# Will this change to a Trainium2 kernel pass its check?

The kernel runs 3 model parts in a row (qwen306, citri, f5) on the 8 cores of one Trainium2 chip. It is written with Tile and Bass and kept as a source tree under src/, which a build step joins into one file. The check builds it, runs it in the instruction-level simulator with the race detector on, and compares the outputs with a reference. The source before the change passes.

## The change

~~~diff
--- a/src/citri/taps.py
+++ b/src/citri/taps.py
@@ -27,14 +27,14 @@
         nc.vector.tensor_copy(w[n + "_bf"], w[n])
     w["squeezed"] = const(f"squeezed{b}", [SQ + 1, 1], BF16)
     nc.vector.memset(w["squeezed"], 1.0)
-def matrices(ctx, b):
-    g, w, n = ctx.nc.gpsimd, ctx.kept[f"citri{b}"], 6
-    w["diag"] = ctx.sb(f"taps_diag{b}", [P, TAPS * KD, P], BF16, plan.DIAG + 7680 * b)
+PIECES = 5
+def matrix(ctx, b, i):
+    w, n = ctx.kept[f"citri{b}"], TAPS * KD // PIECES
+    if i == 0:
+        w["diag"] = ctx.sb(f"taps_diag{b}", [P, TAPS * KD, P], BF16, plan.DIAG + 7680 * b)
     ident = ctx.kept["ident"].unsqueeze(1).to_broadcast([P, n, P])
-    def build(i):
-        taps = w["taps"][:, i : i + n].unsqueeze(2).to_broadcast([P, n, P])
-        return lambda: g.tensor_tensor(w["diag"][:, i : i + n, :], ident, taps, ALU.mult)
-    return [build(i) for i in range(0, TAPS * KD, n)]
+    taps = w["taps"][:, n * i : n * i + n].unsqueeze(2).to_broadcast([P, n, P])
+    ctx.nc.gpsimd.tensor_tensor(w["diag"][:, n * i : n * i + n, :], ident, taps, ALU.mult)
 def biases(ctx, b):
     nc, const, w = ctx.nc, ctx.arena.const, ctx.kept[f"citri{b}"]
     up = [ctx.stream.take(f"cup{b}_{j}") for j in range(3)]
--- a/src/qwen/attention.py
+++ b/src/qwen/attention.py
@@ -63,6 +63,6 @@
             exchange.scatter(self.ctx, self.recv[h], send)
     def steps(self, fill):
         stages = [(2, self.normalize), (0, self.scores), (0, self.shift), (1, self.exponents), (2, self.turn)]
-        stages += [(2, self.evacuate), (3, self.mix), (3, self.store)]
+        stages += [(3, self.evacuate), (5, self.store), (4, self.mix)]
         return pipeline.Pipeline(HEADS * TT, stages, fill)
 
--- a/src/qwen/config.py
+++ b/src/qwen/config.py
@@ -6,5 +6,4 @@
 FRONT, CITRI, HALO = 48, 80, 4
 SPLIT = 384
 OWN = FRONT + CITRI + 2 * HALO
-XCOLS = T + HALO
 
--- a/src/qwen/load.py
+++ b/src/qwen/load.py
@@ -1,4 +1,4 @@
-from src.common.base import ALU, BF16, P
+from src.common.base import ALU, BF16, F32, P
 from src.common.vectors import Columns
 from src.qwen import plan
 from src.qwen.config import HD, KD, TT
@@ -11,11 +11,13 @@
     kept["x"] = []
     for i in range(2):
         tile_of_x(ctx, i, nc.scalar)
-    w = ctx.sb("wqkv", [P, KD, 512], BF16, plan.WQKV)
-    for name, lo, hi in (("q", 0, 256), ("k", 256, 384), ("v", 384, 512)):
-        src = ins[f"qwen306_w_{name}"][:, :].rearrange("(k p) n -> p k n", p=P)
-        nc.sync.dma_start(out=w[:, :, lo:hi], in_=src)
-    kept["vec"] = Columns(ctx, "qwen", ["qwen306_g_a", "qwen306_g_m"], plan.PROB, nc.gpsimd)
+    w = ctx.sb("wqkv", [P, KD * 512], BF16, plan.WQKV)
+    for name, lo, cols in (("q", 0, 256), ("k", 256, 128), ("v", 384, 128)):
+        src = ins[f"qwen306_w_{name}"][:, :].rearrange("(p k) n -> p (k n)", p=P)
+        nc.sync.dma_start(out=w[:, KD * lo : KD * (lo + cols)], in_=src)
+    g_a = ctx.sb("g_a_in", [P, KD], BF16, plan.PROB)
+    nc.gpsimd.dma_start(out=g_a, in_=ins["qwen306_g_a"][:].rearrange("(p k) -> p k", p=P))
+    kept["vec"] = Columns(ctx, "qwen", ["qwen306_g_m"], plan.PROB + 32, nc.gpsimd)
     raw = ctx.sb("trig_raw", [P, 2, TT, HD // 2], BF16, plan.RAW)
     gains = ctx.sb("trig_gain", [P, 2, HD], BF16, plan.RAW + 2048)
     for i, name in enumerate(("qn", "kn")):
@@ -26,11 +28,15 @@
         tile_of_x(ctx, i, nc.sync)
     cos = ctx.sb("cos", [P, TT, 3, HD], BF16, plan.TABLES)
     sin = ctx.sb("sin", [P, TT, 3, HD], BF16, plan.TABLES + 6144)
-    kept.update(wqkv=w, trig_raw=raw, trig_gain=gains, cos=cos, sin=sin)
+    kept.update(wqkv=w, g_a_in=g_a, trig_raw=raw, trig_gain=gains, cos=cos, sin=sin)
 def gain_rows(ctx):
-    w, g = ctx.kept["wqkv"], ctx.kept["vec"]["qwen306_g_a"]
-    for k in range(KD):
-        ctx.nc.vector.tensor_scalar(w[:, k, :], w[:, k, :], g[:, k : k + 1], None, ALU.mult)
+    nc, w, const = ctx.nc, ctx.kept["wqkv"], ctx.arena.const
+    g = const("g_a", [P, KD], F32)
+    nc.vector.tensor_copy(g, ctx.kept["g_a_in"])
+    parts = [w[:, KD * lo : KD * hi].rearrange("p (k n) -> p k n", k=KD) for lo, hi in ((0, 256), (256, 384), (384, 512))]
+    for part in parts:
+        nc.vector.tensor_tensor(part, part, g.unsqueeze(2).to_broadcast(list(part.shape)), ALU.mult)
+    ctx.kept["w_qkv"] = parts
 def tables(ctx, tiles):
     raw, gains, cos, sin = (ctx.kept[n] for n in ("trig_raw", "trig_gain", "cos", "sin"))
     half, n_tiles = HD // 2, tiles.stop - tiles.start
--- a/src/qwen/plan.py
+++ b/src/qwen/plan.py
@@ -4,6 +4,7 @@
 TABLES = WQKV + 8192
 RAW = TABLES + 2 * 6144
 XT = WORK
+OWN_ROWS = XT
 QKT = XT + 16512
 VALS = QKT + 6144
 MIXS = VALS + 2048
--- a/src/qwen/qkv.py
+++ b/src/qwen/qkv.py
@@ -1,13 +1,12 @@
 from src.common import norms, pipeline, turn
 from src.common.base import ACT, ALU, AX, BF16, F32, P, ds
 from src.qwen import plan
-from src.qwen.config import CITRI, EPS, FRONT, HALO, HD, KD, OWN, SCALE, SPLIT, T, TT, XCOLS
+from src.qwen.config import CITRI, EPS, FRONT, HALO, HD, KD, OWN, SCALE, SPLIT, T, TT
 LO, HI = slice(0, HD // 2), slice(HD // 2, HD)
 class Qkv:
     def __init__(self, ctx):
-        self.ctx, nc = ctx, ctx.nc
-        self.xT = ctx.sb("xT", [P, KD, XCOLS + 4], BF16, plan.XT)
-        nc.gpsimd.memset(self.xT[:, :, T:], 0.0)
+        self.ctx = ctx
+        self.xT = ctx.sb("xT", [P, KD, T], BF16, plan.XT)
         self.qkT = ctx.sb("qkT", [P, 3, T], BF16, plan.QKT)
         self.vals = ctx.sb("vals", [P, TT, HD], BF16, plan.VALS)
         self.small = ctx.sb("qk_small", [P, TT, 12], F32, plan.SMALL)
@@ -15,7 +14,7 @@
     def turn_x(self, i):
         t = self.banks["x", i] = self.ctx.bank(f"xturn{i}", [P, KD, P], BF16, i % 2)
         x = self.ctx.kept["x"][i]
-        turn.blocks(self.ctx, t, [x[:, P * k : P * k + P] for k in range(KD)])
+        turn.blocks(self.ctx, t, [x[:, k::KD] for k in range(KD)])
     def evacuate_x(self, i):
         turn.split(self.ctx, self.xT[:, :, P * i : P * i + P], self.banks.pop(("x", i)), 4)
     def square_x(self, i):
@@ -28,9 +27,9 @@
         norms.rsqrt_by_pow(self.ctx, s[:, 3:4], s[:, 1:2])
     def matmuls(self, i):
         ps = self.banks["qkv", i] = self.ctx.bank(f"qkv{i}", [P, 4 * HD], F32, 2 + i % 2)
-        w = self.ctx.kept["wqkv"]
-        for k in range(KD):
-            self.ctx.nc.tensor.matmul(ps, self.xT[:, k, P * i : P * i + P], w[:, k, :], start=k == 0, stop=k == KD - 1)
+        for cols, w in zip((slice(0, 256), slice(256, 384), slice(384, 512)), self.ctx.kept["w_qkv"]):
+            for k in range(KD):
+                self.ctx.nc.tensor.matmul(ps[:, cols], self.xT[:, k, P * i : P * i + P], w[:, k, :], start=k == 0, stop=k == KD - 1)
     def copy_out(self, i):
         nc, ps = self.ctx.nc, self.banks.pop(("qkv", i))
         at = plan.TEMP + (i % plan.TEMP_BUFS) * plan.TEMP_BUF
@@ -70,14 +69,25 @@
         stages = [(4, self.scale), (0, self.turn_x), (1, self.matmuls), (4, self.turn_qk), (2, self.copy_out)]
         stages += [(0, self.evacuate_x), (0, self.square_x), (1, self.x_factor), (2, self.sums)]
         stages += [(2, self.qk_factors), (2, self.rope), (5, self.evacuate_qk)]
-        self.ctx.kept.update(qkT=self.qkT, vals=self.vals, xT=self.xT)
+        self.ctx.kept.update(qkT=self.qkT, vals=self.vals)
         pipeline.run(TT, stages, fill)
+def load_own(ctx):
+    nc, x, me, rows = ctx.nc, ctx.ins["qwen306_x"], ctx.kept["pid_sync"], []
+    for i, (first, n) in enumerate(((me * FRONT, FRONT), (me * CITRI + SPLIT - HALO, CITRI + HALO), (me % 7 * CITRI + SPLIT + CITRI, HALO))):
+        at = plan.OWN_ROWS + 2048 * min(i, 1)
+        if i < 2:
+            tile = ctx.sb(f"x_own{i}", [FRONT, KD * P] if i == 0 else [CITRI + 2 * HALO, KD * P], BF16, at)
+            rows.append(tile)
+        part = tile[:n] if i < 2 else tile[CITRI + HALO :]
+        nc.sync.dma_start(out=part, in_=x[ds(first, n), :])
+    ctx.kept["x_own"] = rows
 def keep_own(ctx):
-    g, xT, me = ctx.nc.gpsimd, ctx.kept["xT"], ctx.kept["pid"]
-    own = ctx.sb("xres", [P, KD, OWN], BF16, plan.XRES)
-    g.tensor_copy(own[:, :, :FRONT], xT[:, :, ds(me * FRONT, FRONT)])
-    g.tensor_copy(own[:, :, FRONT:], xT[:, :, ds(me * CITRI + (SPLIT - HALO), CITRI + 2 * HALO)])
-    left = own[:, :, FRONT : FRONT + HALO]
-    g.tensor_scalar(left, left, ctx.kept["not_first"], None, ALU.mult)
+    nc, own = ctx.nc, ctx.sb("xres", [P, KD, OWN], BF16, plan.XRES)
+    for b, (cols, rows) in enumerate(zip((slice(0, FRONT), slice(FRONT, OWN)), ctx.kept["x_own"])):
+        t = ctx.bank(f"own_turned{b}", [P, KD, rows.shape[0]], BF16, 4 + b)
+        turn.blocks(ctx, t, [rows[:, P * k : P * k + P] for k in range(KD)])
+        nc.scalar.copy(own[:, :, cols], t)
+    for cols, flag in ((slice(FRONT, FRONT + HALO), "not_first"), (slice(OWN - HALO, OWN), "not_last")):
+        nc.vector.tensor_scalar(own[:, :, cols], own[:, :, cols], ctx.kept[flag], None, ALU.mult)
     ctx.kept["xres"] = own
 
--- a/src/schedule.py
+++ b/src/schedule.py
@@ -24,35 +24,38 @@
     arena.close()
 def start(ctx):
     kept = ctx.kept
+    kept["pid_sync"] = ctx.nc.sync.partition_id()
     kept["to_first"] = exchange.ToFirst(ctx)
     consts.first(ctx)
     load.start(ctx)
     consts.build(ctx)
     act.use(ctx, act.EXP)
-    ctx.stream.add(oproj.loads(ctx) + mod.loads(ctx) + mlp.loads(ctx))
+    hidden = mlp.loads(ctx)
+    ctx.stream.add(oproj.loads(ctx) + hidden[:2] + mod.loads(ctx) + hidden[2:])
     ctx.stream.add(citri_ffn.loads(ctx, 0) + citri_ffn.loads(ctx, 1) + prepare.loads(ctx))
     ctx.stream.add(f5_oproj.loads(ctx) + f5_ffn.loads(ctx))
     for b in range(2):
         taps.load(ctx, b)
     mod.load(ctx)
     ctx.stream.start(8)
+    load.gain_rows(ctx)
     kept["vec"].turn(7)
-    load.gain_rows(ctx)
     load.tables(ctx, slice(0, 4))
     consts.flags(ctx)
 def qwen(ctx):
     heads, att = qkv.Qkv(ctx), attention.Attention(ctx)
-    vectors = [lambda: taps.vectors(ctx, 0), lambda: taps.vectors(ctx, 1), lambda: mod.vectors(ctx), lambda: mod.condition(ctx)]
-    steps = att.steps(spread(vectors, 9, 2))
+    steps = att.steps({})
     heads.run(merge({0: [lambda: load.tables(ctx, slice(4, 8))]}, spread([steps.step] * 4, 9)))
-    qkv.keep_own(ctx)
+    qkv.load_own(ctx)
     ctx.stream.start(RING_SLOTS)
     steps.run()
+    qkv.keep_own(ctx)
     prepare.load(ctx)
     oproj.run(ctx, att.recv)
-    build = taps.matrices(ctx, 0) + taps.matrices(ctx, 1)
-    late = {1: [lambda: mod.run(ctx)], 20: [lambda: prepare.widen(ctx)], 22: [lambda: mod.columns(ctx)]}
-    mlp.Mlp(ctx).run(merge(spread(build, 3), late), {1: [lambda: prepare.tables(ctx)]})
+    vectors = [lambda: taps.vectors(ctx, 0), lambda: taps.vectors(ctx, 1), lambda: mod.vectors(ctx), lambda: mod.condition(ctx)]
+    build = [lambda i=i, b=b: taps.matrix(ctx, b, i) for b in range(2) for i in range(taps.PIECES)]
+    late = {5: [lambda: mod.run(ctx)], 20: [lambda: prepare.widen(ctx)], 22: [lambda: mod.columns(ctx)]}
+    mlp.Mlp(ctx).run(merge(spread(vectors, 1), late, spread(build, 7)), {1: [lambda: prepare.tables(ctx)]})
 def citri(ctx):
     def first_wait():
         for work in taps.biases(ctx, 1):
~~~

## Review

The diff puts OWN_ROWS at plan.XT and g_a_in at plan.PROB, and shrinks xT. This look asks where the plan constants of src/qwen lie and which tiles of src/qwen are placed at them.

~~~text
$ grep -rnE 'plan\.[A-Z]|^[A-Z_0-9, ]+ = .*' src/qwen
src/qwen/config.py:1:T, D, HD, FF = 1024, 1024, 128, 3072
src/qwen/config.py:2:KD, TT, FT = D // 128, T // 128, FF // 128
src/qwen/config.py:3:HEADS = 2
src/qwen/config.py:4:EPS = 1e-6
src/qwen/config.py:5:SCALE = 0.088388348
src/qwen/config.py:6:FRONT, CITRI, HALO = 48, 80, 4
src/qwen/config.py:7:SPLIT = 384
src/qwen/config.py:8:OWN = FRONT + CITRI + 2 * HALO
src/qwen/config.py:9:XCOLS = T + HALO
src/qwen/output.py:7:    for b, (name, col, n, at, row) in enumerate((("front", 0, FRONT, plan.Y0F, 0), ("citri", FRONT + HALO, CITRI, plan.Y0C, SPLIT))):
src/qwen/mlp.py:6:GROUPS = ((6, 7, 0), (1, 2, 3), (4, 5))
src/qwen/mlp.py:13:        self.hid = ctx.sb("hid", [P, FT, OWN], BF16, plan.HID)
src/qwen/mlp.py:27:        rstd, at = self.ctx.kept["rstd_m"], plan.GATE + plan.GATE_BUF * (m % 4)
src/qwen/mlp.py:31:        act = self.act[m] = self.ctx.sb(f"act{m}", [P, OWN], F32, plan.GATE + plan.GATE_BUF * (m % 4) + 1088)
src/qwen/mlp.py:51:        self.ctx.kept["y0T"] = self.ctx.sb("y0T", [P, KD, OWN], BF16, plan.Y0)
src/qwen/plan.py:2:XIN = LATE
src/qwen/plan.py:3:WQKV = XIN + 8 * 2048
src/qwen/plan.py:4:TABLES = WQKV + 8192
src/qwen/plan.py:5:RAW = TABLES + 2 * 6144
src/qwen/plan.py:6:XT = WORK
src/qwen/plan.py:7:QKT = XT + 16512
src/qwen/plan.py:8:VALS = QKT + 6144
src/qwen/plan.py:9:MIXS = VALS + 2048
src/qwen/plan.py:10:MIXR = MIXS + 4352
src/qwen/plan.py:11:XRES = MIXR + 4352
src/qwen/plan.py:12:TEMP = XRES + 2176
src/qwen/plan.py:13:TEMP_BUF, TEMP_BUFS = 4 * 768, 3
src/qwen/plan.py:14:SMALL = TEMP + TEMP_BUFS * TEMP_BUF
src/qwen/plan.py:15:PROB = SMALL + 1536
src/qwen/plan.py:16:PROB_BUFS = 3
src/qwen/plan.py:17:PT = PROB + PROB_BUFS * 2048
src/qwen/plan.py:18:PT_BUFS = 3
src/qwen/plan.py:19:END = PT + PT_BUFS * 2048
src/qwen/plan.py:20:X1 = QKT
src/qwen/plan.py:21:XG = X1 + 4352
src/qwen/plan.py:22:SQ = TEMP
src/qwen/plan.py:23:HID = SQ + 2176
src/qwen/plan.py:24:RSTD = HID + 6528
src/qwen/plan.py:25:GATE = RSTD + 544 + 32
src/qwen/plan.py:26:GATE_BUF = 3 * 544
(70 lines in all)
~~~

XT starts at WORK with 16512 bytes before QKT, and OWN_ROWS would reuse it; GATE buffers rotate every four chunks. schedule.py in the diff moves the tap vectors, mod.vectors and mod.condition into the MLP and changes the stream order in start. Which steps of mlp.py take stream slots, run fill and store tiles?

~~~text
$ cat -n src/qwen/mlp.py | sed -n '1,60p'
1	from src.common import pipeline
2	from src.common.base import ACT, ALU, BF16, F32, P
3	from src.common.stream import column_blocks, row_blocks
4	from src.qwen import oproj, plan
5	from src.qwen.config import FT, KD, OWN
6	GROUPS = ((6, 7, 0), (1, 2, 3), (4, 5))
7	def loads(ctx):
8	    gate, up = (column_blocks(f"q{n}", ctx.ins[f"qwen306_w_{n}"], 512) for n in ("gate", "up"))
9	    return [x for pair in zip(gate, up) for x in pair] + row_blocks("qdown", ctx.ins["qwen306_w_down"], 4)
10	class Mlp:
11	    def __init__(self, ctx):
12	        self.ctx, self.banks, self.both, self.act = ctx, {}, {}, {}
13	        self.hid = ctx.sb("hid", [P, FT, OWN], BF16, plan.HID)
14	    def matmuls(self, m):
15	        nc, xg, stream, j = self.ctx.nc, self.ctx.kept["xg"], self.ctx.stream, m // 4
16	        ps = self.banks[m] = self.ctx.bank(f"gate_up{m}", [P, 2, OWN], F32, 4 + m % 4)
17	        cols = slice(P * (m % 4), P * (m % 4) + P)
18	        for i, w in enumerate((stream.take(f"qgate{j}"), stream.take(f"qup{j}"))):
19	            for k in range(KD):
20	                nc.tensor.matmul(ps[:, i, :], w[:, k, cols], xg[:, k, :], start=k == 0, stop=k == KD - 1)
21	        if m == 0:
22	            oproj.factor(self.ctx)
23	        if m % 4 == 3:
24	            stream.done(f"qgate{j}")
25	            stream.done(f"qup{j}")
26	    def scale(self, m):
27	        rstd, at = self.ctx.kept["rstd_m"], plan.GATE + plan.GATE_BUF * (m % 4)
28	        both = self.both[m] = self.ctx.sb(f"gate_up_n{m}", [P, 2, OWN], F32, at)
29	        self.ctx.nc.vector.tensor_tensor(both, self.banks.pop(m), rstd.unsqueeze(1).to_broadcast([P, 2, OWN]), ALU.mult)
30	    def activate(self, m):
31	        act = self.act[m] = self.ctx.sb(f"act{m}", [P, OWN], F32, plan.GATE + plan.GATE_BUF * (m % 4) + 1088)
32	        self.ctx.nc.scalar.activation(act, self.both[m][:, 0, :], ACT.Silu)
33	    def multiply(self, m):
34	        self.ctx.nc.vector.tensor_tensor(self.hid[:, m, :], self.act.pop(m), self.both.pop(m)[:, 1, :], ALU.mult)
35	    def down(self, b):
36	        nc, down = self.ctx.nc, [self.ctx.stream.take(f"qdown{j}") for j in range(FT // 4)]
37	        ps = self.banks[b] = self.ctx.bank(f"down{b}", [P, len(GROUPS[b]), OWN], F32, b)
38	        for i, n in enumerate(GROUPS[b]):
39	            for m in range(FT):
40	                lhs = down[m // 4][:, m % 4, P * n : P * n + P]
41	                nc.tensor.matmul(ps[:, i, :], lhs, self.hid[:, m, :], start=m == 0, stop=m == FT - 1)
42	    def add(self, b):
43	        tiles, ps, kept = GROUPS[b], self.banks.pop(b), self.ctx.kept
44	        cuts = [i for i in range(len(tiles)) if i == 0 or tiles[i] != tiles[i - 1] + 1] + [len(tiles)]
45	        for i, j in zip(cuts, cuts[1:]):
46	            sl = slice(tiles[i], tiles[i] + j - i)
47	            self.ctx.nc.vector.tensor_tensor(kept["y0T"][:, sl], ps[:, i:j], kept["x1"][:, sl], ALU.add)
48	    def run(self, fill, fill_down):
49	        stages = [(0, self.matmuls), (1, self.scale), (1, self.activate), (2, self.multiply)]
50	        pipeline.run(FT, stages, fill)
51	        self.ctx.kept["y0T"] = self.ctx.sb("y0T", [P, KD, OWN], BF16, plan.Y0)
52	        pipeline.run(len(GROUPS), [(0, self.down), (1, self.add)], fill_down)
53	        for j in range(FT // 4):
54	            self.ctx.stream.done(f"qdown{j}")
~~~

Those lines show stream takes of gate and up blocks per four chunks, done at the fourth, and fill run by pipeline.run. Hazards: stream order against mod weights, OWN_ROWS and PROB overlays, two x_own writers, transposes in banks 4 and 5. How does src/common/stream.py hand out and free slots?

~~~text
$ cat -n src/common/stream.py | sed -n '1,70p'
1	from src.common.arena import RING, RING_SLOT, RING_SLOTS
2	from src.common.base import BF16
3	class Stream:
4	    def __init__(self, ctx):
5	        self.ctx, self.loads, self.next, self.tiles, self.open, self.slots = ctx, [], 0, {}, [], RING_SLOTS
6	    def add(self, loads):
7	        self.loads += loads
8	    def start(self, slots=None):
9	        self.slots = slots or self.slots
10	        while self.next < len(self.loads) and len(self.open) < self.slots:
11	            key, shape, parts = self.loads[self.next]
12	            at = RING + RING_SLOT * (self.next % RING_SLOTS)
13	            tile = self.ctx.sb(f"w_{key}", shape, BF16, at)
14	            for src, cols in parts:
15	                self.ctx.nc.sync.dma_start(out=tile if cols is None else tile[:, :, cols], in_=src)
16	            self.tiles[key] = tile
17	            self.open.append(key)
18	            self.next += 1
19	    def take(self, key):
20	        return self.tiles[key]
21	    def done(self, key):
22	        assert self.open[0] == key, (self.open[0], key)
23	        self.open.pop(0)
24	        self.start()
25	def row_blocks(key, weight, rows):
26	    src = weight[:, :].rearrange("(k p) n -> p k n", p=128)
27	    count, cols = src.shape[1] // rows, src.shape[2]
28	    return [(f"{key}{j}", [128, rows, cols], [(src[:, rows * j : rows * j + rows, :], None)]) for j in range(count)]
29	def column_blocks(key, weight, width):
30	    src = weight[:, :].rearrange("(k p) n -> p k n", p=128)
31	    rows, count = src.shape[1], src.shape[2] // width
32	    return [(f"{key}{j}", [128, rows, width], [(src[:, :, width * j : width * j + width], None)]) for j in range(count)]
~~~

The stream file answers slots once printed; the other half of that hazard is which blocks mod takes, since the diff moves mod.run from fill step 1 to 5 and mod.loads behind two hidden blocks. What do mod.loads, vectors, condition and run take and free?

~~~text
$ cat -n src/f5/mod.py | sed -n '1,80p'
1	from src.common import exchange
2	from src.common.base import ACT, ALU, BF16, F32, P
3	from src.common.stream import row_blocks
4	from src.common.vectors import Columns
5	from src.f5 import plan
6	from src.f5.config import KD
7	NAMES = ("cond", "b_mod", "b_q", "b_k", "b_v", "b_o", "b_up", "b_down")
8	def load(ctx):
9	    ctx.kept["f5_cols"] = Columns(ctx, "f5", [f"f5_{n}" for n in NAMES], plan.ROWS)
10	def vectors(ctx):
11	    cols = ctx.kept["f5_cols"]
12	    cols.turn(7)
13	    ctx.kept["f5"] = {n: cols[f"f5_{n}"] for n in NAMES}
14	def loads(ctx):
15	    return row_blocks("mod", ctx.ins["f5_w_mod"], 4)
16	def condition(ctx):
17	    nc, cond, const = ctx.nc, ctx.kept["f5"]["cond"], ctx.arena.const
18	    t = const("silu_t", [P, KD], F32)
19	    nc.scalar.activation(t, cond, ACT.Tanh, scale=0.5)
20	    nc.vector.tensor_scalar(t, t, 0.5, 0.5, ALU.mult, ALU.add)
21	    silu = const("silu", [P, KD], BF16)
22	    nc.vector.tensor_tensor(silu, t, cond, ALU.mult)
23	    ctx.kept["silu"] = silu
24	def run(ctx):
25	    nc, vec, const, silu = ctx.nc, ctx.kept["f5"], ctx.arena.const, ctx.kept["silu"]
26	    ps = ctx.bank("mod_own", [P, 6], F32, 7)
27	    w = [ctx.stream.take(f"mod{j}") for j in range(2)]
28	    for m in range(6):
29	        for k in range(KD):
30	            lhs = w[k // 4][:, k % 4, P * m : P * m + P]
31	            nc.tensor.matmul(ps[:, m : m + 1], lhs, silu[:, k : k + 1], start=k == 0, stop=k == KD - 1)
32	    for j in range(2):
33	        ctx.stream.done(f"mod{j}")
34	    mine = const("mod_mine", [P, 6], F32)
35	    nc.vector.tensor_tensor(mine, ps, vec["b_mod"], ALU.add)
36	    every = ctx.kept["mod_every"] = const("mod_every", [P, 8, 6], F32)
37	    exchange.gather(ctx, every, mine)
38	def columns(ctx):
39	    flat = ctx.kept["mod_every"].rearrange("p r m -> p (r m)")
40	    mod = ctx.kept["mod"] = [flat[:, 8 * j : 8 * j + 8] for j in range(6)]
41	    for j in (1, 4):
42	        ctx.nc.vector.tensor_scalar(mod[j], mod[j], 1.0, None, ALU.add)
~~~

Stream.done pops in order, and mod.run takes mod0 and mod1, frees them, and uses bank 7, which mlp.py line 16 gives gate_up3; both questions are answered. Which spread, merge and pipeline lines fix where fills sit against matmuls and scale, and which lines in src/common use turn or a bank?

~~~text
$ grep -rnE 'def (run|spread|merge|step|turn|blocks|bank|sb|const|next|split)\b|fill|\.bank\(|\.turn\(|RING_SLOTS|partition_id|kept\["pid|not_last|not_first' src/common
src/common/turn.py:1:def blocks(ctx, out, parts):
src/common/turn.py:11:def split(ctx, out, in_, on_dve):
src/common/warm.py:5:    out = ctx.bank(f"warm{ctx.kept['warmed']}", [P, 4, P], F32, bank)
src/common/base.py:11:    def sb(self, name, shape, dtype, at):
src/common/base.py:13:    def bank(self, name, shape, dtype, bank):
src/common/base.py:14:        return self.arena.bank(name, shape, dtype, bank)
src/common/arena.py:4:RING_SLOT, RING_SLOTS = 8192, 13
src/common/arena.py:7:CONST = RING + RING_SLOT * RING_SLOTS
src/common/arena.py:28:    def sb(self, name, shape, dtype, at):
src/common/arena.py:31:    def const(self, name, shape, dtype):
src/common/arena.py:36:    def bank(self, name, shape, dtype, bank):
src/common/stream.py:1:from src.common.arena import RING, RING_SLOT, RING_SLOTS
src/common/stream.py:5:        self.ctx, self.loads, self.next, self.tiles, self.open, self.slots = ctx, [], 0, {}, [], RING_SLOTS
src/common/stream.py:12:            at = RING + RING_SLOT * (self.next % RING_SLOTS)
src/common/consts.py:20:    ctx.kept["pid"] = nc.gpsimd.partition_id()
src/common/consts.py:25:    for i, name in enumerate(("not_first", "not_last")):
src/common/consts.py:27:        nc.gpsimd.tensor_copy(ctx.kept[name], table[:, ds(ctx.kept["pid"] + 8 * i, 1)])
src/common/vectors.py:17:    def turn(self, bank):
src/common/vectors.py:19:        turned = self.ctx.bank(self.name + "_turned", [P, n], BF16, bank)
src/common/pipeline.py:2:    def __init__(self, count, stages, fill=None):
src/common/pipeline.py:3:        self.count, self.stages, self.fill, self.next = count, stages, fill or {}, 0
src/common/pipeline.py:5:    def step(self):
src/common/pipeline.py:10:            for other in self.fill.get(self.next, ()):
src/common/pipeline.py:13:    def run(self):
src/common/pipeline.py:16:def run(count, stages, fill=None):
src/common/pipeline.py:17:    Pipeline(count, stages, fill).run()
src/common/pipeline.py:18:def spread(work, first, step=1, each=1):
src/common/pipeline.py:20:def merge(*fills):
src/common/pipeline.py:22:    for fill in fills:
src/common/pipeline.py:23:        for step, work in fill.items():
~~~

The grep covers spread, merge and the bank lines of src/common. The diff also puts taps.vectors and taps.matrix into the MLP, so the tap side needs its own lines: which bank and which tiles do vectors and load of src/citri/taps.py use?

~~~text
$ cat -n src/citri/taps.py | sed -n '1,60p'
1	from src.citri import plan
2	from src.citri.config import FT, KD, SQ, TAPS
3	from src.common.base import ALU, BF16, F32, P
4	from src.common.vectors import Columns
5	NAMES = ("taps", "g_a", "b_a", "b_up", "b_down", "ls")
6	def load(ctx, b):
7	    nc, ins, const = ctx.nc, ctx.ins, ctx.arena.const
8	    at = plan.MISC + 2688 * b
9	    w_sq = ctx.sb(f"w_sq{b}", [P, KD, SQ], BF16, at)
10	    nc.sync.dma_start(out=w_sq, in_=ins[f"citri_w_sq{b}"][:, :].rearrange("(k p) n -> p k n", p=P))
11	    w_ex = ctx.sb(f"w_ex{b}", [SQ + 1, KD * P], BF16, at + 1152)
12	    nc.sync.dma_start(out=w_ex[:SQ, :], in_=ins[f"citri_w_ex{b}"][:, :])
13	    nc.sync.dma_start(out=w_ex[SQ:, :], in_=ins[f"citri_b_ex{b}"][:].unsqueeze(0))
14	    b_sq = const(f"b_sq_in{b}", [SQ, 1], BF16)
15	    nc.sync.dma_start(out=b_sq, in_=ins[f"citri_b_sq{b}"][:].unsqueeze(1))
16	    cols = Columns(ctx, f"citri{b}", [f"citri_{n}{b}" for n in NAMES], plan.MISC + 5376 + 256 * b)
17	    ctx.kept[f"citri{b}"] = dict(cols=cols, w_sq=w_sq, w_ex=w_ex, b_sq_in=b_sq)
18	def vectors(ctx, b):
19	    nc, const, w = ctx.nc, ctx.arena.const, ctx.kept[f"citri{b}"]
20	    w["cols"].turn(7)
21	    for n in NAMES:
22	        w[n] = w["cols"][f"citri_{n}{b}"]
23	    w["half_ls"] = const(f"half_ls{b}", [P, KD], F32)
24	    nc.vector.tensor_scalar(w["half_ls"], w["ls"], 0.5, None, ALU.mult)
25	    for n in ("b_a", "b_down", "g_a", "taps"):
26	        w[n + "_bf"] = const(f"{n}_bf{b}", list(w[n].shape), BF16)
27	        nc.vector.tensor_copy(w[n + "_bf"], w[n])
28	    w["squeezed"] = const(f"squeezed{b}", [SQ + 1, 1], BF16)
29	    nc.vector.memset(w["squeezed"], 1.0)
30	def matrices(ctx, b):
31	    g, w, n = ctx.nc.gpsimd, ctx.kept[f"citri{b}"], 6
32	    w["diag"] = ctx.sb(f"taps_diag{b}", [P, TAPS * KD, P], BF16, plan.DIAG + 7680 * b)
33	    ident = ctx.kept["ident"].unsqueeze(1).to_broadcast([P, n, P])
34	    def build(i):
35	        taps = w["taps"][:, i : i + n].unsqueeze(2).to_broadcast([P, n, P])
36	        return lambda: g.tensor_tensor(w["diag"][:, i : i + n, :], ident, taps, ALU.mult)
37	    return [build(i) for i in range(0, TAPS * KD, n)]
38	def biases(ctx, b):
39	    nc, const, w = ctx.nc, ctx.arena.const, ctx.kept[f"citri{b}"]
40	    up = [ctx.stream.take(f"cup{b}_{j}") for j in range(3)]
41	    ps = ctx.bank(f"c_bias{b}", [P, FT + 1], F32, 7)
42	    def columns(tiles):
43	        for m in tiles:
44	            for k in range(KD):
45	                lhs = up[k // 2][:, k % 2, P * m : P * m + P]
46	                nc.tensor.matmul(ps[:, m : m + 1], lhs, w["b_a_bf"][:, k : k + 1], start=k == 0, stop=k == KD - 1)
47	    def sums():
48	        for k in range(KD):
49	            nc.tensor.matmul(ps[:SQ, FT:], w["w_sq"][:, k, :], w["b_down_bf"][:, k : k + 1], start=k == 0, stop=k == KD - 1)
50	        w["up_bias"] = const(f"up_bias{b}", [P, FT], F32)
51	        nc.vector.tensor_tensor(w["up_bias"], ps[:, :FT], w["b_up"], ALU.add)
52	        w["sq_bias"] = const(f"sq_bias{b}", [SQ, 1], F32)
53	        nc.vector.tensor_tensor(w["sq_bias"], ps[:SQ, FT:], w["b_sq_in"], ALU.add)
54	    return [lambda t=t: columns(range(t, t + 3)) for t in range(0, FT, 3)] + [sums]
~~~

taps.vectors turns its columns in bank 7, the bank of gate_up3, as mod.vectors does. In pipeline.py, step is defined at line 5, spread at line 18 and merge at line 20. Do fills at a step run before the next chunk takes its bank, and in which order do stages and fills run?

~~~text
$ cat -n src/common/pipeline.py | sed -n '1,26p'
1	class Pipeline:
2	    def __init__(self, count, stages, fill=None):
3	        self.count, self.stages, self.fill, self.next = count, stages, fill or {}, 0
4	        self.steps = count + max(lag for lag, _ in stages)
5	    def step(self):
6	        if self.next < self.steps:
7	            for lag, stage in self.stages:
8	                if 0 <= self.next - lag < self.count:
9	                    stage(self.next - lag)
10	            for other in self.fill.get(self.next, ()):
11	                other()
12	            self.next += 1
13	    def run(self):
14	        while self.next < self.steps:
15	            self.step()
16	def run(count, stages, fill=None):
17	    Pipeline(count, stages, fill).run()
18	def spread(work, first, step=1, each=1):
19	    return {first + step * (i // each): work[i : i + each] for i in range(0, len(work), each)}
20	def merge(*fills):
21	    out = {}
22	    for fill in fills:
23	        for step, work in fill.items():
24	            out.setdefault(step, []).extend(work)
25	    return out
~~~

The pipeline lines decide the written order of the bank 7 users in the MLP; arena.sb and arena.bank, defined in src/common/arena.py at lines 28 and 36, are read next for what they do with a reused bank or address. Is an older tile released there at once or only after its readers?

~~~text
$ cat -n src/common/arena.py | sed -n '1,75p'
1	from contextlib import ExitStack
2	from concourse import mybir
3	BANK = 2048
4	RING_SLOT, RING_SLOTS = 8192, 13
5	RING = 0
6	LATE = RING + 8 * RING_SLOT
7	CONST = RING + RING_SLOT * RING_SLOTS
8	CONST_BYTES = 10240
9	WORK = CONST + CONST_BYTES
10	LIMIT = 192 * 1024
11	def nbytes(shape, dtype):
12	    size = mybir.dt.size(dtype)
13	    for n in shape[1:]:
14	        size *= n
15	    return size
16	class Arena:
17	    def __init__(self, tc):
18	        self.tc, self.stack = tc, ExitStack()
19	        self.sbuf = self.stack.enter_context(tc.sbuf_pool(name="arena", bufs=1))
20	        self.psum = self.stack.enter_context(tc.psum_pool(name="banks", bufs=1))
21	        self.const_at = CONST
22	        self.count = 0
23	    def close(self):
24	        self.stack.close()
25	    def tag(self):
26	        self.count += 1
27	        return f"t{self.count}"
28	    def sb(self, name, shape, dtype, at):
29	        assert at % 32 == 0 and at + nbytes(shape, dtype) <= LIMIT, (name, at)
30	        return self.sbuf.tile(list(shape), dtype, name=name, tag=self.tag(), offset=at)
31	    def const(self, name, shape, dtype):
32	        at = self.const_at
33	        self.const_at += -(-nbytes(shape, dtype) // 32) * 32
34	        assert self.const_at <= CONST + CONST_BYTES, name
35	        return self.sb(name, shape, dtype, at)
36	    def bank(self, name, shape, dtype, bank):
37	        return self.psum.tile(list(shape), dtype, name=name, tag=self.tag(), offset=bank * BANK)
~~~

The grep pointed to vectors.py lines 17 to 19 for turn. What does turn write and read, and when is the raw column tile at PROB, which the diff shifts by 32 bytes, last read?

~~~text
$ cat -n src/common/vectors.py | sed -n '1,40p'
1	from src.common.base import BF16, F32, P
2	class Columns:
3	    def __init__(self, ctx, name, names, rows_at, queue=None):
4	        n, self.ctx, self.name, self.where, self.cols = 0, ctx, name, {}, None
5	        parts = []
6	        for v in names:
7	            ap = ctx.ins[v]
8	            flat = ap[:] if len(ap.shape) == 1 else ap[:, :].flatten()
9	            count = flat.shape[0] // P
10	            parts.append((flat.rearrange("(k p) -> k p", p=P), n, count))
11	            self.where[v] = slice(n, n + count)
12	            n += count
13	        assert n <= P
14	        self.rows = ctx.sb(name + "_rows", [n, P], BF16, rows_at)
15	        for src, first, count in parts:
16	            (queue or ctx.nc.sync).dma_start(out=self.rows[first : first + count, :], in_=src)
17	    def turn(self, bank):
18	        n = self.rows.shape[0]
19	        turned = self.ctx.bank(self.name + "_turned", [P, n], BF16, bank)
20	        self.ctx.nc.tensor.transpose(turned, self.rows, self.ctx.kept["ident"][:n, :n])
21	        self.cols = self.ctx.arena.const(self.name + "_cols", [P, n], F32)
22	        self.ctx.nc.vector.tensor_copy(self.cols, turned)
23	    def __getitem__(self, v):
24	        return self.cols[:, self.where[v]]
~~~

Step 3 runs matmuls(3) into bank 7, then mod.vectors turns in bank 7; scale(3), the reader of gate_up3, comes at step 4. arena.bank leaves overlaps to psum.tile. What does the library do when a tile at a used offset is asked for while an older one is read later?

~~~text
$ grep -rnE 'overlap|released|deadlock|program order|out of order|offset=|reorder' docs
(library or docs, not printed)
~~~

The docs lines printed did not show it. Within the library, what is said of a pool tile with an explicit offset, its release, and a cycle of waits?

~~~text
$ grep -rnE 'offset: int|``offset|`offset=|with an offset|explicit offset|[Dd]eadlock|program order|still in use|after (it was|its|being) release|manual_schedule' lib/concourse/tile.py
(library or docs, not printed)
~~~

Line 93 of lib/concourse/tile.py speaks of slot state without addresses and of a deadlock from scheduling anyway. Around it, what do lines 60 to 139 say the scheduler does when f5_turned wants bank 7 while scale(3) has yet to read gate_up3?

~~~text
$ cat -n lib/concourse/tile.py | sed -n '60,139p'
(library or docs, not printed)
~~~

Lines 60 to 139 of tile.py do not say whether the scheduler may lift scale(3) ahead of the copy of f5_turned. That stays open, with the attention banks and row addresses. Does the changed kernel get past bank 7 at MLP step 3?

## Verdict

1. The change moves taps.vectors for both blocks, mod.vectors and mod.condition from the attention fill to MLP steps 1, 2, 3 and 4, and mod.run from step 1 to 5.
2. pipeline.py:7-11 runs the stages of a step first, then its fill. At step 3, mlp.py:16 puts gate_up3 in bank 4 + 3 = 7. Its reader scale(3), at mlp.py:29 on vector, has lag 1 and comes at step 4.
3. Between them, mod.vectors calls turn(7) (mod.py:12). vectors.py:19-22 takes bank 7, transposes on tensor and copies on vector. Before the change, mod.vectors stood in the attention fill and mod.run took bank 7 at MLP step 1.
4. The transpose needs the bank that scale(3) must still read; the copy stands ahead of scale(3) on vector and needs the transpose. In that order the waits form a cycle. Whether the scheduler may reorder vector was not read; deadlock is likely.
5. Steps 1 and 2 precede gate_up3, and mod.run at step 5 follows scale(3): closed by the same lines.
6. Stream: gate and up block 0 are freed at step 3, then mod0 and mod1 at step 5, the order of the new list (stream.py:22). Closed for those blocks.
7. Still open, unread: attention's turn banks with evacuate at lag 3, the OWN_ROWS reuse of xT, bytes over the vector rows. Step 4 weighs most.

Forecast: deadlock.

## The check

~~~text
tile_stack_qwen306_citri_f5.py: 38 modules, 1393 lines
E   concourse.bass_interp.DeadlockException: Deadlock detected!
E   Tile f5_turned_1480 (needed by I-1481, InstMatmult from src/common/vectors.py:20) is waiting for a slot of tag 't245' of pool 'banks' (bufs=1); live tiles on the bytes of that tag's free slots: gate_up3_1454.
E   Tile w_qdown1_1582 (needed by I-1583, InstDMACopy from src/common/stream.py:15) is waiting for a slot of tag 't256' of pool 'arena' (bufs=1); live tiles on the bytes of that tag's free slots: w_mod0_201.
E   If tiles on the same bytes must be live at the same time, give one of them other bytes, for example with offset= or a larger ring window.
Core 0 deadlocked waiting for tile slot f5_turned_1480 (space=PSUM, bytes=262144, tag=Some("t245_banks_98")) in I-1481
Core 0 deadlocked waiting for tile slot w_qdown1_1582 (space=SB, bytes=1048576, tag=Some("t256_arena_95")) in I-1583
(cores stuck: [0]; every core's waits and its program are in check.log)
1 failed
~~~

## Finding the cause

The build showed the deadlock: f5_turned waits for the live gate_up3 in bank 7. Starting the four fills one step earlier would put mod.vectors at step 2. Step 0 also runs oproj.factor (mlp.py:22), so which banks does src/qwen/oproj.py hold then, and when are they read?

~~~text
$ cat -n src/qwen/oproj.py | sed -n '1,60p'
1	from src.common import act, norms
2	from src.common.base import ACT, ALU, BF16, F32, P
3	from src.common.stream import row_blocks
4	from src.qwen import plan
5	from src.qwen.config import D, HEADS, KD, OWN
6	GROUPS = ((0, 1, 2), (3, 4, 5), (6, 7))
7	def loads(ctx):
8	    return row_blocks("qwo", ctx.ins["qwen306_w_o"], 4)
9	def run(ctx, mixes):
10	    nc, kept, stream = ctx.nc, ctx.kept, ctx.stream
11	    xres, gain = kept["xres"], kept["vec"]["qwen306_g_m"]
12	    x1 = ctx.sb("x1", [P, KD, OWN], F32, plan.X1)
13	    xg = ctx.sb("xg", [P, KD, OWN], BF16, plan.XG)
14	    sq = ctx.sb("x1_sq", [P, KD, OWN], BF16, plan.SQ)
15	    w = [stream.take(f"qwo{j}") for j in range(4)]
16	    banks = [ctx.bank(f"attn_out{b}", [P, len(g), OWN], F32, b) for b, g in enumerate(GROUPS)]
17	    for h in range(HEADS):
18	        for b, tiles in enumerate(GROUPS):
19	            for n in tiles:
20	                for r in range(8):
21	                    row = HEADS * r + h
22	                    lhs = w[row // 4][:, row % 4, P * n : P * n + P]
23	                    first = h == 0 and r == 0 and n == tiles[0]
24	                    last = h == HEADS - 1 and r == 7
25	                    nc.tensor.matmul(banks[b][:, n - tiles[0], :], lhs, mixes[h][:, r, :], start=first, stop=last, skip_group_check=True)
26	    for j in range(4):
27	        stream.done(f"qwo{j}")
28	    act.use(ctx, act.LN_EXP)
29	    for b, tiles in enumerate(GROUPS):
30	        sl = slice(tiles[0], tiles[-1] + 1)
31	        nc.vector.tensor_tensor(x1[:, sl], banks[b], xres[:, sl], ALU.add)
32	        nc.vector.tensor_tensor(xg[:, sl], x1[:, sl], gain[:, sl].unsqueeze(2).to_broadcast([P, len(tiles), OWN]), ALU.mult)
33	        nc.scalar.activation(sq[:, sl], x1[:, sl], ACT.Square)
34	    kept.update(x1=x1, xg=xg, x1_sq=sq)
35	def factor(ctx):
36	    sq = ctx.kept["x1_sq"]
37	    total = ctx.bank("x1_total", [P, OWN], F32, 3)
38	    norms.sum_over_features(ctx, total, [sq[:, k, :] for k in range(KD)])
39	    rstd = ctx.sb("rstd_m", [P, OWN], F32, plan.RSTD)
40	    norms.rsqrt_by_log(ctx, rstd, total, 1 / D)
41	    act.use(ctx, act.SILU)
42	    ctx.kept["rstd_m"] = rstd
~~~

The first text asks about oproj.py alone; bank 7 may have other holders in the interval. Which lines of src/ take a PSUM bank at all, so that a turn in bank 7 at MLP steps 0 to 2 can be held against each of them?

~~~text
$ grep -rnE '\.bank\(|\.turn\(|warm\.' src
src/citri/squeeze.py:13:    ps = ctx.bank(f"squeezed{b}", [1, SQ], F32, 7)
src/citri/squeeze.py:23:    total = ctx.bank(f"sq_total{b}", [SQ, 1], F32, 7)
src/citri/squeeze.py:26:    ex = ctx.bank(f"excited{b}", [P, KD], F32, 6)
src/citri/output.py:7:    t = ctx.bank("y1_turned", [OWN, KD, P], BF16, 2)
src/citri/conv.py:8:        u = ctx.bank(f"conv_{name}{half}", [P, 3, width], F32, bank)
src/citri/conv.py:22:    row = ctx.bank("conv_mean0", [1, width], F32, 6)
src/citri/conv.py:42:    mean = ctx.bank(f"mean_{name}", [P, width], F32, 6)
src/citri/conv.py:54:    var = ctx.bank(f"ln_var_{name}", [P, width], F32, 6)
src/citri/taps.py:20:    w["cols"].turn(7)
src/citri/taps.py:41:    ps = ctx.bank(f"c_bias{b}", [P, FT + 1], F32, 7)
src/citri/ffn.py:14:        self.out = [ctx.bank(f"c_down{b}_{half}", [P, 3, width], F32, 4 + half) for half in range(2)]
src/citri/ffn.py:17:        ps = self.banks[m] = self.ctx.bank(f"c_up{self.b}_{m}", [P, self.width], F32, m % 4)
src/qwen/output.py:8:        t = ctx.bank(f"y0_{name}_turned", [n, KD, P], BF16, 2 + b)
src/qwen/mlp.py:16:        ps = self.banks[m] = self.ctx.bank(f"gate_up{m}", [P, 2, OWN], F32, 4 + m % 4)
src/qwen/mlp.py:37:        ps = self.banks[b] = self.ctx.bank(f"down{b}", [P, len(GROUPS[b]), OWN], F32, b)
src/qwen/attention.py:20:        s = self.s[n] = self.ctx.bank(f"s{n}", [P, wide], F32, 2 * (n % 2))
src/qwen/attention.py:35:        self.turned[n] = self.ctx.bank(f"pturn{n}", [P, blocks, P], BF16, 4 + n % 2)
src/qwen/attention.py:48:                self.banks[g] = self.ctx.bank(f"mix{h}_{g}", [P, hi - lo], F32, 6 + g % 2)
src/qwen/qkv.py:15:        t = self.banks["x", i] = self.ctx.bank(f"xturn{i}", [P, KD, P], BF16, i % 2)
src/qwen/qkv.py:29:        ps = self.banks["qkv", i] = self.ctx.bank(f"qkv{i}", [P, 4 * HD], F32, 2 + i % 2)
src/qwen/qkv.py:63:        t = self.banks["t", i] = self.ctx.bank(f"qkturn{i}", [P, 3, P], BF16, 4 + i % 2)
src/qwen/qkv.py:87:        t = ctx.bank(f"own_turned{b}", [P, KD, rows.shape[0]], BF16, 4 + b)
src/qwen/oproj.py:16:    banks = [ctx.bank(f"attn_out{b}", [P, len(g), OWN], F32, b) for b, g in enumerate(GROUPS)]
src/qwen/oproj.py:37:    total = ctx.bank("x1_total", [P, OWN], F32, 3)
src/schedule.py:42:    kept["vec"].turn(7)
src/schedule.py:73:    warm.matmuls(ctx, 12, 7)
src/schedule.py:80:    warm.matmuls(ctx, 8, 7)
src/common/warm.py:5:    out = ctx.bank(f"warm{ctx.kept['warmed']}", [P, 4, P], F32, bank)
src/common/base.py:14:        return self.arena.bank(name, shape, dtype, bank)
src/common/vectors.py:19:        turned = self.ctx.bank(self.name + "_turned", [P, n], BF16, bank)
src/f5/mod.py:12:    cols.turn(7)
src/f5/mod.py:26:    ps = ctx.bank("mod_own", [P, 6], F32, 7)
src/f5/attention.py:9:    qk = [ctx.bank(f"f5_qk{i}", [P, T], F32, i) for i in range(2)]
src/f5/attention.py:10:    vs = ctx.bank("f5_v_sum", [P, TT, P], F32, 4)
src/f5/attention.py:34:    swapped = ctx.bank(f"f5_swap{i}", [P, T], F32, 2 + i)
src/f5/attention.py:45:        self.mix_bank = ctx.bank("f5_mix", [P, T], F32, 6)
src/f5/attention.py:52:        s = self.s[n] = self.ctx.bank(f"f5_s{n}", [P, T], F32, n % 4)
src/f5/attention.py:63:        self.turned[n] = self.ctx.bank(f"f5_pturn{n}", [P, TT, P], BF16, 4 + n % 2)
src/f5/ffn.py:13:        self.out = ctx.bank("f5_down", [P, KD, OWN], F32, 0)
src/f5/ffn.py:16:        ps = self.banks[m] = self.ctx.bank(f"f5_up{m}", [P, OWN], F32, 3 + m % 4)
(47 lines in all)
~~~

The bank list prints 40 of its 47 lines. The message also names w_qdown1 waiting for w_mod0, which mod.run frees later than before. Do further lines of check.log name other tiles or instructions as stuck, apart from these two and their followers?

~~~text
$ grep -rnE 'waiting for (a )?(tile )?slot|live tiles on|is blocked|waits? on' check.log
24606:Core 0 deadlocked waiting for tile slot f5_turned_1480 (space=PSUM, bytes=262144, tag=Some("t245_banks_98")) in instruction I-1481
24607:Core 0 deadlocked waiting for tile slot w_qdown1_1582 (space=SB, bytes=1048576, tag=Some("t256_arena_95")) in instruction I-1583
33820:E   Tile f5_turned_1480 (needed by I-1481, InstMatmult from src/common/vectors.py:20) is waiting for a slot of tag 't245' of pool 'banks' (bufs=1); live tiles on the bytes of that tag's free slots: gate_up3_1454.
33821:E   Tile w_qdown1_1582 (needed by I-1583, InstDMACopy from src/common/stream.py:15) is waiting for a slot of tag 't256' of pool 'arena' (bufs=1); live tiles on the bytes of that tag's free slots: w_mod0_201.
~~~

check.log names two stuck tiles: f5_turned behind gate_up3, and w_qdown1 behind w_mod0. In MLP steps 0 to 2 the bank list shows gate_up0 to gate_up2 in banks 4 to 6 and x1_total in bank 3. Does starting the four fills at step 0 let the kernel pass?

The message says that f5_turned waits for a slot on whose bytes gate_up3 is live. In MLP step 3, matmuls(3) puts gate_up3 in bank 4 + 3 = 7 (mlp.py:16); the fill of that step is mod.vectors, whose turn(7) takes bank 7 too. The reader that would free gate_up3, scale(3), comes at step 4 on vector, behind the vector copy of f5_turned (vectors.py:22), which needs the blocked transpose. Hence the cycle. w_qdown1 follows from it: it waits for w_mod0, which mod.run at step 5 reads and frees, after the blocked turn. The line that set it off is spread(vectors, 1) in src/schedule.py, which puts the third entry of vectors at step 3. With 0 the third turn comes at step 2.

~~~diff
--- a/src/schedule.py
+++ b/src/schedule.py
@@ -55,7 +55,7 @@
     vectors = [lambda: taps.vectors(ctx, 0), lambda: taps.vectors(ctx, 1), lambda: mod.vectors(ctx), lambda: mod.condition(ctx)]
     build = [lambda i=i, b=b: taps.matrix(ctx, b, i) for b in range(2) for i in range(taps.PIECES)]
     late = {5: [lambda: mod.run(ctx)], 20: [lambda: prepare.widen(ctx)], 22: [lambda: mod.columns(ctx)]}
-    mlp.Mlp(ctx).run(merge(spread(vectors, 1), late, spread(build, 7)), {1: [lambda: prepare.tables(ctx)]})
+    mlp.Mlp(ctx).run(merge(spread(vectors, 0), late, spread(build, 7)), {1: [lambda: prepare.tables(ctx)]})
 def citri(ctx):
     def first_wait():
         for work in taps.biases(ctx, 1):
~~~

The build likely orders all instructions: the turns in bank 7 fall in steps 0, 1 and 2, before gate_up3, and mod.run at step 5 follows scale(3). The kernel likely passes the comparison with the reference.

~~~text
tile_stack_qwen306_citri_f5.py: 38 modules, 1393 lines
Relative error of output 0 in the simulator: 2.975e-03
Relative error of output 1 in the simulator: 3.545e-03
Relative error of output 2 in the simulator: 4.466e-03
1 passed
~~~

## Why

Tile's scheduler stopped the build with a deadlock: f5_turned waits while gate_up3 is live. In MLP step 3, matmuls(3) takes bank 7 for gate_up3 (src/qwen/mlp.py:16), and that step's fill, mod.vectors, takes bank 7 for f5_turned (src/f5/mod.py:12, src/common/vectors.py:19). In the written order, scale(3), which reads gate_up3, comes at step 4 on vector, after the copy of f5_turned, which needs the blocked transpose. With spread(vectors, 0) in src/schedule.py, mod.vectors came at step 2 and the check passed. That patch moved all four fills; w_qdown1 behind w_mod0 is likely a consequence, which the runs do not isolate.

In these runs, a turn in bank 7 written between matmuls(3) and scale(3) failed, while MLP fills that took bank 7 before matmuls(3), or after scale(3) and before matmuls(7), held.

Read before the verdict: src/qwen/mlp.py:1-60, src/common/stream.py:1-70, src/f5/mod.py:1-80, src/citri/taps.py:1-60, src/common/pipeline.py:1-26, src/common/arena.py:1-75, src/common/vectors.py:1-40, lib/concourse/tile.py:60-139.
